# Will this change to a Trainium2 kernel pass its check?

The kernel runs 3 model parts in a row (swinl, fnetl, tinyllama) on the 8 cores of one Trainium2 chip. It is written with Tile and Bass and kept as a source tree under src/, which a build step joins into one file. The check builds it, runs it in the instruction-level simulator with the race detector on, and compares the outputs with a reference. The source before the change passes.

## The change

~~~diff
--- a/src/common/stream.py
+++ b/src/common/stream.py
@@ -1,4 +1,4 @@
-RING = 4
+RING = 8
 HEAD = 10
 PIECE = 4096
 class Stream:
--- a/src/schedule.py
+++ b/src/schedule.py
@@ -70,21 +70,21 @@
     nc.scalar.preload_act_table(ACT.Gelu_apprx_tanh)
     fnetl_loads.channels(k, "sin_d", k.pool_side, k.rank_pool)
     k.stream.until("sin_t", k.exchange.passed())
-    k.stream.pieces(2)
-    warm(k, 3, 4, hot(k, "w_v"))
+    k.stream.pieces(3)
+    warm(k, 2, 4, hot(k, "w_v"))
     consts.one_hot(k, 7)
     tables.spread(k, 2)
     consts.mean8(k, 3)
     warm(k, 3, 4, hot(k, "w_v"))
     inputs.gain(k, 7)
     oproj.begin(k)
-    warm(k, 5, 6, hot(k, "w_v"))
+    warm(k, 4, 6, hot(k, "w_v"))
     mix.transpose(k, 0, 4)
     ln_in.more_columns(k)
-    warm(k, 2, 6, hot(k, "w_v"))
+    warm(k, 1, 6, hot(k, "w_v"))
     oproj.add(k, 0)
     mix.transpose(k, 1, 5)
-    warm(k, 2, 6, hot(k, "w_v"))
+    warm(k, 1, 6, hot(k, "w_v"))
     oproj.add(k, 1)
     mix.transpose(k, 2, 3)
     oproj.residual(k)
@@ -96,14 +96,14 @@
     ln_mid.to_channels(k)
     k.stream.pieces(2, k.exchange.passed())
     tables.transpose(k, (4, 5, 6))
-    warm(k, 6, 7, hot(k, "w_v"))
+    warm(k, 4, 7, hot(k, "w_v"))
     ln_mid.send(k, "d", k.at["h2cg1"])
     k.pe.wait(k.at["w_up1"], k.at["h2cg0_sent"])
-    warm(k, 6, 7, hot(k))
+    warm(k, 4, 7, hot(k))
     mlp.up_pieces(k, (4, 5, 6))
     mlp.down_channels(k, (0, 1, 7))
     ln_mid.send(k, "e")
-    k.stream.pieces(4, k.exchange.passed())
+    k.stream.pieces(3, k.exchange.passed())
     fourier.begin(k)
     mlp.up(k, "d", (4, 5, 6))
     warm(k, 2, 0, hot(k))
@@ -112,18 +112,17 @@
         mlp.down(k, batch, i, n, bank, lane)
 def fnetl_down(k):
     fnetl_mlp.down(k, 2, 2, 4, (k.dve, k.act))
-    k.stream.pieces(3, k.exchange.passed())
     tokens.begin_second(k, 2, 3, 6)
 def fnetl(k):
     dve, act = k.dve, k.act
     both = dve, act
-    k.stream.pieces(2, k.at["x1_1"], k.at["x_got_sent"], *(k.at[f"mix_got{m}_sent"] for m in range(3)))
+    k.stream.pieces(5, k.at["x1_1"], k.at["x_got_sent"], *(k.at[f"mix_got{m}_sent"] for m in range(3)))
     for i in range(3):
         fourier.add(k, i)
-    warm(k, 2, 0, hot(k))
+        warm(k, (4, 4, 1)[i], 0, hot(k))
     fourier.send_rows(k)
     fourier.positions(k, 2, 1, 7, act)
-    warm(k, 2, 0, hot(k))
+    warm(k, 1, 0, hot(k))
     fourier.channels(k, 2, 0, both)
     fourier.send(k, 2)
     k.stream.pieces(4, k.exchange.passed())
@@ -135,44 +134,44 @@
     tokens.add(k, "yf", 2, 3, 6)
     tokens.first(k, 2, 3, 6, lambda: rest_down(k, ("d", 0, 0, 3, act)), tokens.nothing, lambda: rest_down(k, ("d", 0, 1, 7, act), ("d", 1, 0, 3, act)))
     tokens.send_transposed(k, "xT2", "x1hi", "xT2", 2, 3, 2, dve)
-    k.stream.pieces(8, k.exchange.passed())
+    k.stream.pieces(10, k.exchange.passed())
     tokens.low_part(k, 2)
     mlp.up(k, "e", (7, 3, 7))
     tokens.begin_first(k, 0, 2, 2)
     gate_up.fold(k, 0)
     rest_down(k, ("d", 1, 1, 6, dve))
+    k.pe.wait(k.at["xT2_sent"])
+    warm(k, 3, 4, hot(k))
     fnetl_mlp.up(k, "xT2", (4, 5, 0, 1))
     tokens.add(k, "yf", 0, 2, 2)
     tokens.first(k, 0, 2, 2, lambda: fnetl_down(k), lambda: rest_down(k, ("d", 2, 0, 3, act)), lambda: rest_down(k, ("d", 2, 1, 7, act), ("e", 0, 0, 3, act)))
     tokens.send_transposed(k, "xT01", "x1hi", "xT01", 0, 2, 7, dve)
-    mlp.send_parts(k, "d")
+    for a in range(2):
+        tokens.low_part(k, a)
     rest_down(k, ("e", 0, 1, 0, act), ("e", 1, 0, 1, act), ("e", 1, 1, 3, act))
     tokens.add(k, "red2_", 2, 3, 6)
     tokens.second_statistics(k, 2, 3, 6, lambda: mlp.critical_rows(k, 0, 0), tokens.nothing, lambda: mlp.critical_rows(k, 1, 1))
     tokens.second(k, 2, 3, 6)
     tokens.send_transposed(k, "z", "y1o", "xT2", 2, 3, 7, dve)
+    inputs.squares(k)
+    inputs.scale(k, 6)
+    for batch in "de":
+        mlp.send_parts(k, batch)
     k.stream.until("w_dn3_3", k.exchange.passed())
-    mlp.send_parts(k, "e")
-    inputs.squares(k)
-    gate_up.fold(k, 1)
+    gate_up.fold(k, 1, 2)
     fnetl_mlp.up(k, "xT01", (2, 3, 0, 1))
-    inputs.scale(k, 6)
-    gate_up.fold(k, 2)
-    for a in range(2):
-        tokens.low_part(k, a)
 def halves(k, a):
     for n in range(2):
         fnetl_mlp.down_half(k, a, 0, n, (6, 2)[a] + n)
     fnetl_mlp.send(k, a, k.at["z"])
 def tinyllama(k):
     inputs.sort(k)
-    gate_up.fold(k, 3, 4)
+    gate_up.fold(k, 3, 4, 5)
     gate_up.matmuls(k, (0, 1, 2))
     halves(k, 0)
     gate_up.matmuls(k, (3,))
     halves(k, 1)
     gate_up.matmuls(k, (4,))
-    gate_up.fold(k, 5)
     mlp.finish(k, 6, k.at["y0c0"], k.at["y0c1"])
     k.stream.until("w_dn3_5", k.at["y0_0"], k.at["y0_1"])
     mlp.send_rows(k)
~~~

## Review

The diff raises RING from 4 to 8 in src/common/stream.py, changes the counts of four stream.pieces calls and removes a fifth. How does Stream use RING, which semaphores, slots or queues does it index with it, and what does each piece wait for?

~~~text
$ cat -n src/common/stream.py | sed -n '1,80p'
1	RING = 4
2	HEAD = 10
3	PIECE = 4096
4	class Stream:
5	    def __init__(self, k):
6	        self.k, self.n, self.queue, self.begun = k, 0, [], []
7	        self.ring = [k.tc.alloc_semaphore(f"load_{i}") for i in range(RING + HEAD)]
8	    def add(self, loads, piece=PIECE):
9	        for name, dst, src in loads:
10	            rows = dst.shape[1] if len(dst.shape) == 3 else 1
11	            step = rows
12	            while step > 1 and 2 * step * dst.shape[-1] > piece:
13	                step = -(-step // 2)
14	            for lo in range(0, rows, step):
15	                hi = min(lo + step, rows)
16	                part = (dst, src) if rows == 1 else (dst[:, lo:hi, :], src[:, lo:hi, :])
17	                self.queue.append((name if hi == rows else None, *part))
18	    def until(self, last, *after):
19	        self.k.sp.wait(*after)
20	        while self.issue() != last:
21	            pass
22	    def pieces(self, n, *after):
23	        self.k.sp.wait(*after)
24	        for _ in range(n):
25	            self.issue()
26	    def issue(self):
27	        k = self.k
28	        name, dst, src = self.queue.pop(0)
29	        i, turn = (RING + self.n, 0) if self.n < HEAD else ((self.n - HEAD) % RING, (self.n - HEAD) // RING)
30	        self.n += 1
31	        if turn:
32	            k.sp.wait((self.ring[i], 16 * turn))
33	        k.nc.sync.dma_start(out=dst, in_=src).then_inc(self.ring[i], 16)
34	        self.begun.append((self.ring[i], 16 * (turn + 1)))
35	        if name:
36	            assert name not in k.at, name
37	            k.at[name], self.begun = self.begun, []
38	        return name
39	class Side:
40	    def __init__(self, k, lane, name):
41	        self.k, self.lane, self.name, self.n = k, lane, name, 0
42	    def load(self, parts, *after):
43	        sem = self.k.tc.alloc_semaphore(f"{self.name}_{self.n}")
44	        self.n += 1
45	        self.lane.wait(*after)
46	        for dst, src in parts:
47	            self.lane.e.dma_start(out=dst, in_=src).then_inc(sem, 16)
48	        return sem, 16 * len(parts)
~~~

Stream allocates RING + HEAD semaphores, 14 before and 18 now. The hazards are the semaphore supply, a ring count, a destination still live, and sync-queue order. Which lines over src allocate semaphores, define passed, or call pieces, until and stream.add?

~~~text
$ grep -rnE 'alloc_semaphore|def passed|stream\.|Stream\(|RING' src
src/schedule.py:36:        k.stream.add(loads)
src/schedule.py:38:        k.stream.add(loads, 2048)
src/schedule.py:41:    k.stream.until("w_k")
src/schedule.py:43:    k.stream.until("w_v")
src/schedule.py:45:    k.stream.until("w_dn1")
src/schedule.py:72:    k.stream.until("sin_t", k.exchange.passed())
src/schedule.py:73:    k.stream.pieces(2)
src/schedule.py:97:    k.stream.pieces(2, k.exchange.passed())
src/schedule.py:106:    k.stream.pieces(4, k.exchange.passed())
src/schedule.py:115:    k.stream.pieces(3, k.exchange.passed())
src/schedule.py:120:    k.stream.pieces(2, k.at["x1_1"], k.at["x_got_sent"], *(k.at[f"mix_got{m}_sent"] for m in range(3)))
src/schedule.py:129:    k.stream.pieces(4, k.exchange.passed())
src/schedule.py:138:    k.stream.pieces(8, k.exchange.passed())
src/schedule.py:154:    k.stream.until("w_dn3_3", k.exchange.passed())
src/schedule.py:177:    k.stream.until("w_dn3_5", k.at["y0_0"], k.at["y0_1"])
src/common/stream.py:1:RING = 4
src/common/stream.py:7:        self.ring = [k.tc.alloc_semaphore(f"load_{i}") for i in range(RING + HEAD)]
src/common/stream.py:29:        i, turn = (RING + self.n, 0) if self.n < HEAD else ((self.n - HEAD) % RING, (self.n - HEAD) // RING)
src/common/stream.py:43:        sem = self.k.tc.alloc_semaphore(f"{self.name}_{self.n}")
src/common/lanes.py:3:        self.e, self.sem, self.n, self.seen = engine, tc.alloc_semaphore(f"{name}_lane"), 0, {}
src/common/exchange.py:6:        got, sent = tc.alloc_semaphore(f"got_{self.n}", fresh=True), tc.alloc_semaphore(f"sent_{self.n}")
src/common/exchange.py:13:    def passed(self):
src/common/gather.py:8:    got, sent, copied = k.tc.alloc_semaphore(f"{name}_got", fresh=True), k.tc.alloc_semaphore(f"{name}_sent"), k.tc.alloc_semaphore(f"{name}_own")
src/common/kernel.py:14:        self.stream, self.exchange = Stream(self), Exchange(self)
~~~

The grep listed the allocations in stream.py, lanes.py, exchange.py and gather.py, and the stream calls of src/schedule.py, but not their loads. Following those calls: what loads enter the queue and in what order?

~~~text
$ cat -n src/schedule.py | sed -n '1,80p'
1	from src import stores
2	from src.common import consts
3	from src.common.kernel import Kernel
4	from src.common.types import ACT
5	from src.common.warm import warm
6	from src.fnetl import fourier
7	from src.fnetl import loads as fnetl_loads
8	from src.fnetl import mlp as fnetl_mlp
9	from src.fnetl import plan as fnetl_plan
10	from src.fnetl import tables, tokens
11	from src.swinl import attention, ln_in, ln_mid
12	from src.swinl import loads as swinl_loads
13	from src.swinl import mix, mlp, oproj
14	from src.swinl import plan as swinl_plan
15	from src.tinyllama import down, gate_up, inputs
16	from src.tinyllama import loads as tiny_loads
17	from src.tinyllama import plan as tiny_plan
18	def run(tc, ins, outs):
19	    k = Kernel(tc, ins)
20	    k.put_dram(swinl_plan.DRAM + fnetl_plan.DRAM + tiny_plan.DRAM)
21	    for plan in (consts.PLAN, swinl_plan.PLAN, fnetl_plan.PLAN, tiny_plan.PLAN):
22	        k.put(plan)
23	    done = {}
24	    with tc.tile_critical(name="stack", done=done):
25	        start(k)
26	        swinl(k)
27	        fnetl(k)
28	        tinyllama(k)
29	        k.close(done, stores.arrivals(k))
30	    stores.run(k, outs)
31	def hot(k, name="w_up1"):
32	    return k.t[name][:].rearrange("p k c -> p (k c)")[:, :512]
33	def start(k):
34	    nc, t = k.nc, k.t
35	    for loads in (swinl_loads.stream(k), swinl_loads.stream_out(k), swinl_loads.stream_mlp(k), fnetl_loads.stream_tables(k)):
36	        k.stream.add(loads)
37	    for loads in (fnetl_loads.stream(k), tiny_loads.stream_gate_up(k), tiny_loads.stream_down(k)):
38	        k.stream.add(loads, 2048)
39	    nc.scalar.preload_act_table(ACT.Exp)
40	    swinl_loads.small(k)
41	    k.stream.until("w_k")
42	    swinl_loads.tables(k, k.sp_side, 0, 1)
43	    k.stream.until("w_v")
44	    swinl_loads.tables(k, k.sp_side, 1, 2)
45	    k.stream.until("w_dn1")
46	    consts.first(k)
47	    k.pe.wait(k.at["ident"])
48	    warm(k, 46, 7, t["ident"], 128)
49	    ln_in.normalize(k)
50	    ln_in.columns(k)
51	    warm(k, 8, 7, t["ident"], 128)
52	    consts.reversal(k)
53	    k.at["v_ones"] = k.pool.mark(nc.gpsimd.memset(t["v"][:, :, :, 32:33], 1.0))
54	    nc.gpsimd.remote_dma_hostgen_rebase()
55	    ln_in.transposed(k)
56	    ln_in.row_columns(k)
57	    consts.windows(k)
58	    k.rank_pool = nc.gpsimd.partition_id()
59	    swinl_loads.block(k, k.rank_pool)
60	    swinl_loads.small_late(k)
61	    tiny_loads.small(k)
62	    fnetl_loads.small(k)
63	def second_loads(k):
64	    k.pool.wait(k.at["s2"])
65	    fnetl_loads.channels(k, "cos_d", k.pool_side, k.rank_pool)
66	    k.exchange.send("x_got", k.t["x_got"][:], k.t["x_own"][:], k.at["x_own"], rearrange="R (S b) f -> S (R b) f")
67	def swinl(k):
68	    nc = k.nc
69	    attention.run(k, lambda: second_loads(k))
70	    nc.scalar.preload_act_table(ACT.Gelu_apprx_tanh)
71	    fnetl_loads.channels(k, "sin_d", k.pool_side, k.rank_pool)
72	    k.stream.until("sin_t", k.exchange.passed())
73	    k.stream.pieces(2)
74	    warm(k, 3, 4, hot(k, "w_v"))
75	    consts.one_hot(k, 7)
76	    tables.spread(k, 2)
77	    consts.mean8(k, 3)
78	    warm(k, 3, 4, hot(k, "w_v"))
79	    inputs.gain(k, 7)
80	    oproj.begin(k)
~~~

The same grep put def passed at src/common/exchange.py line 13 beside the allocations at line 6, and showed nothing of its body. Three of the five stream.pieces calls that the diff changes or removes take its result as the guard: what does passed return, and does it depend on the place in the program where it is called?

~~~text
$ cat -n src/common/exchange.py | sed -n '1,60p'
1	class Exchange:
2	    def __init__(self, k):
3	        self.k, self.n, self.marks = k, 0, []
4	    def send(self, name, dst, src, *after, **form):
5	        k, tc = self.k, self.k.tc
6	        got, sent = tc.alloc_semaphore(f"got_{self.n}", fresh=True), tc.alloc_semaphore(f"sent_{self.n}")
7	        self.n += 1
8	        k.pool.wait(*after)
9	        i = k.nc.gpsimd.remote_dma_broadcast_einops(dst, src, remote_sem=got, local_sem=sent, **form)
10	        k.at[name] = got, i.ins.remote_sem_inc()
11	        k.at[name + "_sent"] = sent, k.nc.gpsimd.remote_dma_broadcast_local_sem_inc
12	        k.sent.append(k.at[name + "_sent"])
13	    def passed(self):
14	        k = self.k
15	        k.pool.wait(*self.marks)
16	        self.marks = [k.pool.mark(k.nc.gpsimd.memset(k.t["passed"][:], 0.0))]
17	        return self.marks[0]
~~~

passed marks a gpsimd memset, and its place decides; schedule.py lines 34 to 38 gave the queue order: swinl streams, fnetl tables, fnetl weights, then gate_up and down. Where does the tinyllama plan place its streamed tiles?

~~~text
$ cat -n src/tinyllama/plan.py | sed -n '1,60p'
1	from src.common.types import BF16, F32
2	DRAM = [("y2g", [96, 2048], BF16, True)]
3	PLAN = [
4	    ("w_gu", "w_l3", 0, [128, 2, 16, 704], BF16),
5	    ("w_dn3", "w_l3", 45056, [128, 6, 2048], BF16),
6	    ("g_rows", "const", 7168, [16, 128], BF16),
7	    ("g_col", "const", 7424, [128, 16], F32),
8	    ("ms", "const", 7488, [128, 8], F32),
9	    ("rms_own", "w_dft", 32320, [128, 2], F32),
10	    ("rms", "w_dft", 32352, [128, 2], F32),
11	    ("square", "w_dft", 32384, [128, 128], BF16),
12	    ("zT", "w_dft", 17408, [128, 8, 128], BF16),
13	    ("th", "w_dft", 4096, [128, 704], F32),
14	    ("hid3", "w_dft", 6912, [128, 704], BF16),
15	    ("hidT3", "w_in", 4608, [128, 6, 128], BF16),
16	    ("part3", "x2", 23392, [128, 2048], BF16),
17	    ("y2", "w_in", 21248, [96, 256], BF16),
18	    ("gated", "w_dft", 8704, [128, 704], F32),
19	    ("red3", "x2", 17760, [96, 2048], BF16),
20	]
~~~

From the imports in src/schedule.py, the streams come from three loads modules, whose destinations are not yet shown. Which tiles do the tinyllama stream functions load, in which order, and in how many rows per tile, so that pieces can be counted against the calls?

~~~text
$ grep -rnE '.*' src/tinyllama/loads.py
1:from src.swinl.loads import tiled
2:def stream_down(k):
3:    w, src = k.t["w_dn3"], k.ins["tinyllama_w_down"]
4:    return [(f"w_dn3_{m}", w[: min(128, 704 - 128 * m), m, :], src[128 * m : min(128 * m + 128, 704), :]) for m in range(6)]
5:def stream_gate_up(k):
6:    w, out = k.t["w_gu"][:].rearrange("p i (s k) n -> p i s k n", s=2), []
7:    for kt in range(8):
8:        for i, name in enumerate(("gate", "up")):
9:            src = k.ins["tinyllama_w_" + name].rearrange("(s k p) n -> p s k n", s=2, p=128)
10:            out.append((f"gu_{name}{kt}", w[:, i, :, kt, :], src[:, :, kt, :]))
11:    return out
12:def small(k):
13:    k.at["g_rows"] = k.pool_side.load([(k.t["g_rows"][:], k.ins["tinyllama_g_m"].rearrange("(k c) -> k c", c=128))])
~~~

The same queue order begins after the tables with the fnetl weights, and nothing printed shows their destinations. For the calls pieces(3) at line 73 and pieces(5) at line 120: which fnetl tiles are streamed and in which order?

~~~text
$ cat -n src/fnetl/loads.py | sed -n '1,60p'
1	import concourse.bass as bass
2	from src.fnetl.config import NORM_ROWS
3	from src.swinl.loads import runs, tiled
4	def stream_tables(k):
5	    return [(name, k.t["t_rows"][:, j], tiled(k.ins["fnetl_" + name])) for j, name in enumerate(("cos_t", "sin_t"))]
6	def stream(k):
7	    return [("w_up2", k.t["w_up2"][:], tiled(k.ins["fnetl_w_m0up"])), ("w_dn2", k.t["w_dn2"][:], runs(k.ins["fnetl_w_m0down"]))]
8	def channels(k, name, side, rank):
9	    i = ("cos_d", "sin_d").index(name)
10	    rows = k.ins["fnetl_" + name].rearrange("(j q) c -> j q c", q=128)[:, bass.ds(rank * 16, 16), :]
11	    k.at[name] = side.load([(k.t["cs"][:, i, :], rows)])
12	def small(k):
13	    names = ["fnetl_" + n for n in (*NORM_ROWS, "b_m0down")]
14	    parts = [(k.t["rows2"][:, i, :], k.ins[n].rearrange("(h c) -> h c", c=128)) for i, n in enumerate(names)]
15	    parts.append((k.t["b_up2b"][:], k.ins["fnetl_b_m0up"].rearrange("(p k) -> p k", p=128)))
16	    k.at["rows2"] = k.pool_side.load(parts)
~~~

The guards on the calls suggest that some streamed tiles lie over memory that earlier phases used. Following the plan imported at line 14 of src/schedule.py: where do the swinl tiles lie, and which tiles share their bytes?

~~~text
$ cat -n src/swinl/plan.py | sed -n '1,75p'
1	from src.common.types import BF16, F32
2	DRAM = [("y0g", [1024, 784], BF16, False)]
3	PLAN = [
4	    ("w_q", "w_in", 0, [128, 6, 384], BF16),
5	    ("w_k", "w_in", 4608, [128, 6, 384], BF16),
6	    ("w_v", "w_in", 9216, [128, 6, 384], BF16),
7	    ("vtab", "w_in", 13824, [128, 3, 480], BF16),
8	    ("w_o", "w_o", 0, [128, 6, 768], BF16),
9	    ("w_up1", "w_mlp1", 0, [128, 6, 384], BF16),
10	    ("w_dn1", "w_mlp1", 4608, [128, 3, 768], BF16),
11	    ("colb", "const", 1152, [128, 48], BF16),
12	    ("rows", "const", 1248, [6, 128], BF16),
13	    ("cols", "const", 1504, [128, 60], F32),
14	    ("b_o", "const", 1760, [1, 768], BF16),
15	    ("b_dn1", "const", 3296, [1, 768], BF16),
16	    ("st1", "const", 4832, [128, 2, 12], F32),
17	    ("mv1", "const", 4928, [128, 2, 4], F32),
18	    ("mx", "const", 4960, [128, 6, 4], F32),
19	    ("rs", "const", 5056, [128, 3, 8], F32),
20	    ("st2", "const", 5152, [128, 12], F32),
21	    ("mv2", "const", 5216, [128, 4], F32),
22	    ("xw", "w_in", 16704, [128, 2, 768], BF16),
23	    ("p", "w_in", 19776, [128, 2, 4, 256], BF16),
24	    ("xn", "w_l3", 0, [128, 2, 768], BF16),
25	    ("hT", "w_l3", 3072, [128, 6, 256], BF16),
26	    ("qT", "w_l3", 6144, [128, 3, 256], BF16),
27	    ("kT", "w_l3", 7680, [128, 3, 256], BF16),
28	    ("v", "w_l3", 9216, [128, 2, 12, 33], BF16),
29	    ("pT", "w_l3", 25088, [128, 4, 8, 128], BF16),
30	    ("mix", "w_l3", 14912, [128, 3, 2, 128], BF16),
31	    ("mix_got", "w_l3", 17984, [128, 3, 2, 128], BF16),
32	    ("mixT", "w_l3", 19520, [128, 2, 3, 4, 32], BF16),
33	    ("x_own", "w_l3", 33280, [128, 768], BF16),
34	    ("x_got", "w_l3", 21056, [128, 768], BF16),
35	    ("b_v", "w_l3", 24128, [1, 384], BF16),
36	    ("x1", "x2", 0, [128, 768], F32),
37	    ("xn2", "x2", 3072, [128, 768], BF16),
38	    ("y0", "x2", 4608, [128, 768], BF16),
39	    ("h2c", "x2", 6144, [128, 6, 48], BF16),
40	    ("h2de", "x2", 6720, [128, 480], BF16),
41	    ("h2cg", "w_l3", 45056, [128, 8, 6, 48], BF16),
42	    ("hidc", "w_l3", 49664, [128, 3, 3, 128], BF16),
43	    ("partc", "w_l3", 51968, [128, 6, 384], BF16),
44	    ("redc", "w_l3", 56576, [128, 6, 384], BF16),
45	    ("h2deg", "w_in", 0, [128, 8, 480], BF16),
46	    ("red5", "w_l3", 61440, [128, 5, 768], BF16),
47	    ("hidd", "w_in", 7680, [128, 3, 3, 128], BF16),
48	    ("part5", "w_in", 9984, [128, 5, 768], BF16),
49	    ("hide", "x2", 21856, [128, 3, 2, 128], BF16),
50	    ("x1c", "w_o", 0, [128, 768], BF16),
51	]
~~~

The tinyllama plan puts w_gu at w_l3 0 to 45056 and w_dn3 at w_l3 45056, over swinl tiles such as mix, mix_got, x_got, pT and h2cg; the loads give queue order w_up2, w_dn2, gate_up, w_dn3. Where does the fnetl plan, imported at schedule.py line 9, place w_up2, w_dn2 and its other tiles?

~~~text
$ cat -n src/fnetl/plan.py | sed -n '1,75p'
1	from src.common.types import BF16, F32
2	DRAM = [("y1g", [256, 1024], BF16, True)]
3	PLAN = [
4	    ("cs", "w_dft", 0, [128, 2, 1024], BF16),
5	    ("tT", "w_dft", 4096, [128, 3, 2, 384], BF16),
6	    ("t_rows", "w_dft", 8704, [128, 2, 3, 384], BF16),
7	    ("rows2", "x2", 14848, [8, 5, 128], BF16),
8	    ("w_up2", "w_mlp2", 0, [128, 8, 512], BF16),
9	    ("w_dn2", "w_mlp2", 8192, [128, 4, 1024], BF16),
10	    ("gains", "x2", 13824, [128, 4, 128], BF16),
11	    ("b_up2b", "const", 5280, [128, 4], BF16),
12	    ("b_up2", "const", 5312, [128, 4], F32),
13	    ("x1o", "w_dft", 30528, [128, 3, 96], BF16),
14	    ("xs", "w_dft", 29184, [128, 3, 128], BF16),
15	    ("pq", "w_dft", 27648, [128, 2, 384], BF16),
16	    ("xrow", "x2", 7680, [16, 3, 8, 128], BF16),
17	    ("part2", "w_o", 0, [128, 3, 1024], BF16),
18	    ("red2", "w_dft", 13312, [128, 3, 1024], BF16),
19	    ("x1hi", "w_o", 6144, [128, 3, 128], BF16),
20	    ("x1lo", "w_o", 6912, [128, 3, 128], BF16),
21	    ("y1o", "w_o", 7680, [128, 3, 128], BF16),
22	    ("st3", "w_dft", 32128, [128, 3, 6], F32),
23	    ("mv3", "w_dft", 32224, [128, 3, 8], F32),
24	    ("x1f", "w_in", 19200, [128, 3, 128], F32),
25	    ("hid2", "w_dft", 8704, [128, 4, 3, 128], BF16),
26	    ("t1", "w_dft", 11776, [128, 3, 128], F32),
27	    ("xTo", "w_dft", 31104, [128, 3, 128], BF16),
28	    ("xT01", "w_dft", 19456, [128, 8, 2, 128], BF16),
29	    ("xT2", "w_dft", 23552, [128, 8, 128], BF16),
30	    ("z_rows", "out", 7168, [128, 1024], BF16),
31	]
~~~

w_up2 gives 4 pieces and w_dn2 4, so w_gu pieces 1 to 5 now go at line 120 (before 1 and 2), to 9 at 129, to 19 at 138. Hazards: w_gu pieces 3, 4 and 5 over x_got, x_own and xn, many of pieces 6 to 19 over swinl tiles; semaphore supply; moved squares and scale with bank 6. What do squares and scale read, write and wait for?

~~~text
$ cat -n src/tinyllama/inputs.py | sed -n '1,70p'
1	from src.common import norm
2	from src.common.types import ACT, BF16, OP
3	from src.tinyllama.config import EPS
4	def gain(k, bank):
5	    nc, t = k.nc, k.t
6	    k.take(bank)
7	    k.pe.wait(k.at["g_rows"], k.at["ident"])
8	    pt = k.arena.bank(bank, dtype=BF16)[:, :16]
9	    k.dve.wait(k.pe.mark(nc.tensor.transpose(pt, t["g_rows"][:], t["ident"][:16, :16])))
10	    k.at["g_col"] = k.dve.mark(nc.vector.tensor_copy(t["g_col"][:], pt))
11	    k.give([k.at["g_col"]], bank)
12	def sort(k):
13	    nc, t = k.nc, k.t
14	    k.dve.wait(k.at["z"], k.at["v_red2_2"])
15	    for h in range(8):
16	        src = t["xT2"][:, :, 16 * h : 16 * h + 16]
17	        k.at[f"zT{h}"] = k.dve.mark(nc.vector.tensor_copy(t["zT"][:, h, :].rearrange("p (r b) -> p r b", b=16), src))
18	def rows(k, bank):
19	    nc, t = k.nc, k.t
20	    k.take(bank)
21	    k.pe.wait(k.at["zT7"])
22	    out = k.arena.bank(bank, dtype=BF16)
23	    for h in range(8):
24	        inst = nc.tensor.transpose(out[:, 128 * h : 128 * h + 128], t["zT"][:, h, :], t["ident"][:])
25	    k.act.wait(k.pe.mark(inst))
26	    k.at["z_rows"] = k.act.mark(nc.scalar.copy(t["z_rows"][:], out))
27	    k.give([k.at["z_rows"]], bank)
28	def squares(k):
29	    k.act.wait(k.at["y1o2"])
30	    k.at["squares"] = k.act.mark(k.nc.scalar.activation(k.t["square"][:], k.t["y1o"][:, 2, :], ACT.Square, accum_out=k.t["ms"][:, 0:1]))
31	def scale(k, bank):
32	    nc, t = k.nc, k.t
33	    ms, own = t["ms"], t["rms_own"]
34	    k.take(bank)
35	    k.pe.wait(k.at["squares"])
36	    out = k.arena.bank(bank)[:, :1]
37	    m = k.pe.mark(nc.tensor.matmul(out, lhsT=t["mean8"][:], rhs=ms[:, 0:1], start=True, stop=True))
38	    k.dve.wait(m)
39	    m = k.dve.mark(nc.vector.tensor_scalar(out=ms[:, 1:2], in0=out, scalar1=1.0 / 128, scalar2=EPS, op0=OP.mult, op1=OP.add))
40	    k.give([m], bank)
41	    r = norm.rsqrt(k, ms[:, 2:3], ms[:, 1:2], m)
42	    k.dve.wait(r)
43	    k.dve.then(nc.vector.tensor_scalar_mul(own[:, 0:1], ms[:, 2:3], 0.5))
44	    m = k.dve.mark(nc.vector.tensor_tensor(out=own[:, 1:2], in0=ms[:, 2:3], in1=own[:, 0:1], op=OP.mult))
45	    k.exchange.send("rms", t["rms"][:], own[:16, :], m, repeat="R b f -> S (R b) f")
~~~

squares reads y1o row 2 and waits for y1o2 on the act lane, and scale takes and gives bank 6 and sends rms, so both carry their own guards. The diff also groups fold 1 and 2 and brings fold 5 forward. What does gate_up.fold wait for and write, and which pieces do fold and matmuls need?

~~~text
$ cat -n src/tinyllama/gate_up.py | sed -n '1,60p'
1	from src.common.types import ACT, BF16, OP
2	from src.tinyllama.config import CHUNKS
3	BANKS = ((0, 1), (4, 5))
4	def fold(k, *tiles):
5	    nc, w, g = k.nc, k.t["w_gu"], k.t["g_col"]
6	    for kt in tiles:
7	        lo, hi, ready = w[:, :, kt, :], w[:, :, 8 + kt, :], (k.at[f"gu_gate{kt}"], k.at[f"gu_up{kt}"], k.at["g_col"])
8	        k.act.wait(*ready)
9	        scaled = k.act.mark(nc.scalar.activation(hi, hi, ACT.Identity, scale=g[:, 8 + kt : 9 + kt]))
10	        k.dve.wait(*ready)
11	        k.dve.wait(k.dve.mark(nc.vector.tensor_scalar_mul(lo, lo, g[:, kt : kt + 1])), scaled)
12	        k.at[f"w_gu{kt}"] = k.dve.mark(nc.vector.tensor_tensor(out=lo, in0=lo, in1=hi, op=OP.add))
13	def matmuls(k, tiles, chunks=(0, 1)):
14	    nc, t = k.nc, k.t
15	    for c in chunks:
16	        if tiles[0] == 0:
17	            k.take(*BANKS[c])
18	    for kt in tiles:
19	        k.pe.wait(k.at[f"zT{kt}"], k.at[f"w_gu{kt}"])
20	        for c in chunks:
21	            lo, hi = CHUNKS[c]
22	            for i, b in enumerate(BANKS[c]):
23	                inst = nc.tensor.matmul(k.arena.bank(b)[:, : hi - lo], lhsT=t["zT"][:, kt, :], rhs=t["w_gu"][:, i, kt, lo:hi], start=kt == 0, stop=kt == 7)
24	            if kt == 7:
25	                k.at[f"gu{c}"] = k.pe.mark(inst)
26	def silu(k, c):
27	    nc, t = k.nc, k.t
28	    lo, hi = CHUNKS[c]
29	    g, u = (k.arena.bank(b)[:, : hi - lo] for b in BANKS[c])
30	    th, gated = t["th"][:, lo:hi], t["gated"][:, lo:hi]
31	    k.act.wait(k.at[f"gu{c}"], k.at["rms"])
32	    k.dve.wait(k.act.mark(nc.scalar.activation(th, g, ACT.Tanh, scale=t["rms"][:, 0:1])), k.at["rms"])
33	    k.dve.then(nc.vector.scalar_tensor_tensor(out=gated, in0=th, scalar=1.0, in1=g, op0=OP.add, op1=OP.mult))
34	    k.at[f"hid3_{c}"] = k.dve.mark(nc.vector.scalar_tensor_tensor(out=t["hid3"][:, lo:hi], in0=u, scalar=t["rms"][:, 1:2], in1=gated, op0=OP.mult, op1=OP.mult))
35	    k.give([k.at[f"hid3_{c}"]], *BANKS[c])
36	def transpose(k, c, b):
37	    nc, t = k.nc, k.t
38	    lo, hi = CHUNKS[c]
39	    k.take(b)
40	    k.pe.wait(k.at[f"hid3_{c}"])
41	    pt = k.arena.bank(b, dtype=BF16)[:, :384].rearrange("p (k c) -> p k c", c=128)
42	    for j in range(3):
43	        at = lo + 128 * j
44	        w = min(128, hi - at)
45	        inst = nc.tensor.transpose(pt[:w, j, :], t["hid3"][:, at : at + w], t["ident"][:])
46	    k.act.wait(k.pe.mark(inst))
47	    if c == 0:
48	        done = k.act.mark(nc.scalar.copy(t["hidT3"][:, :3, :], pt))
49	    else:
50	        nc.scalar.copy(t["hidT3"][:, 3:5, :], pt[:, :2, :])
51	        done = k.act.mark(nc.scalar.copy(t["hidT3"][:64, 5, :], pt[:64, 2, :]))
52	    k.at[f"hidT3_{c}"] = done
53	    k.give([done], b)
~~~

fold waits for both loads of its row on act and dve, names no bank or pool step, and its loads are queued before w_dn3_3. Left open is the guard x1_1 at schedule.py line 120 for w_gu pieces over swinl tiles. Which lines touch xn, hT, pT, mix, mixT, x_got and x_own, and on which lane is x1 marked?

~~~text
$ grep -rnE 't\["(xn|hT|v|mix|mix_got|mixT|pT|x_own|x_got|b_v)"\]|x1_|at\["x_got|mix_got\{' src/swinl
src/swinl/mix.py:10:    out = t["mix"][:, m].rearrange("p s (h c) -> p s h c", c=32)
src/swinl/mix.py:13:    k.exchange.send(f"mix_got{m}", t["mix_got"][:, m], t["mix"][:, m], k.at[f"mix{m}"], rearrange="R (S b) i c -> S (R b) i c")
src/swinl/mix.py:17:    k.pe.wait(k.at[f"mix_got{m}"])
src/swinl/mix.py:20:        inst = nc.tensor.transpose(pt[:, i, :], t["mix_got"][:, m, i, :], t["ident"][:])
src/swinl/mix.py:24:        dst = t["mixT"][:, :, m, :, 16 * (1 - i) : 16 * (2 - i)].rearrange("p h w b -> p w h b")
src/swinl/ln_mid.py:10:        k.dve.wait(k.at[f"x1_{n}"])
src/swinl/ln_in.py:26:    x, xn, ready = t["xw"], t["xn"], []
src/swinl/ln_in.py:43:            m = nc.tensor.transpose(banks[kt // 4][:, kt % 4, 128 * i : 128 * i + 128], t["xn"][:, i, :].rearrange("p (c k) -> p k c", k=6)[:, kt, :], t["ident"][:])
src/swinl/ln_in.py:49:        k.at[f"hT{kt}"] = k.dve.mark(nc.vector.tensor_scalar(out=t["hT"][:, kt, :], in0=banks[0][:, kt, :], scalar1=col(k, "g_a", kt), scalar2=col(k, "b_a", kt), op0=OP.mult, op1=OP.add))
src/swinl/ln_in.py:51:        k.at[f"hT{kt}"] = k.act.mark(nc.scalar.activation(t["hT"][:, kt, :], banks[1][:, kt - 4, :], ACT.Identity, bias=col(k, "b_a", kt), scale=col(k, "g_a", kt)))
src/swinl/attention.py:64:        done.append(copy(k, lane, k.t["pT"][:, p % 4, part], k.arena.bank(bank, dtype=BF16).rearrange("p (j c) -> p j c", c=128)[:, part]))
src/swinl/attention.py:79:                inst = nc.tensor.matmul(out[:, slot, h % 4, :], lhsT=t["pT"][:, p % 4, 4 * j + 2 * kt + slot, :], rhs=t["v"][:, kt, h, :], start=kt == 0, stop=kt == 1)
src/swinl/loads.py:28:    k.at["b_v"] = k.act_side.load([(t["b_v"][:], ins["swinl_b_v"][:].unsqueeze(0))])
src/swinl/loads.py:31:    k.at["x_own"] = k.pool_side.load([(k.t["x_own"][:], k.ins["swinl_x"][bass.ds((rank % 2) * 128, 128), :])], *after)
src/swinl/qkv.py:11:        inst = nc.tensor.matmul(out, lhsT=t[w][:, kt, 128 * m : 128 * m + 128], rhs=t["hT"][:, kt, :], start=i == 0, stop=i == 5)
src/swinl/qkv.py:38:    k.pe.wait(k.at["w_v"], k.at["b_v"], k.at["ones"])
src/swinl/qkv.py:40:    nc.tensor.matmul(out, lhsT=t["ones"][:], rhs=t["b_v"][:, c].unsqueeze(1).to_broadcast([1, 2, 128]), start=True, stop=False, skip_group_check=True)
src/swinl/qkv.py:43:            inst = nc.tensor.matmul(out[:, i, :], lhsT=t["hT"][:, kt, 128 * i : 128 * i + 128], rhs=t["w_v"][:, kt, c], start=False, stop=kt == 5, skip_group_check=True)
src/swinl/qkv.py:48:    k.at[f"v{m}"] = copy(k, lane, k.t["v"][:, :, 4 * m : 4 * m + 4, :32], src)
src/swinl/oproj.py:14:                lhsT=t["mixT"][:, h, m].rearrange("p w j -> p (w j)"),
src/swinl/oproj.py:20:            k.at[f"x1_{n}"] = k.pe.mark(inst)
src/swinl/oproj.py:23:    k.pe.wait(k.at["x_got"])
src/swinl/oproj.py:25:        nc.tensor.matmul(k.arena.bank(n)[:, :384], lhsT=t["ident"][:], rhs=t["x_got"][:, 384 * n : 384 * n + 384], start=False, stop=False)
~~~

The last result showed x1_1 marked on the pe lane after the output projection, with the touches of xn, hT, pT, mix_got, mixT, x_got and b_v in src/swinl read by pe or feeding its products. Nothing printed shows the semaphore supply or tokens.low_part.

## Verdict

1. The change lets eight ring loads be outstanding, issues pieces earlier, and moves fold, squares, scale, low_part and send_parts. 2. stream.py lines 29 to 34 take slot, turn and wait from the same RING, and each piece waits for the earlier increment of its slot, so the counts stay ordered. 3. w_up2 and w_dn2 make 4 + 4 pieces. The running totals at schedule.py lines 120, 129 and 138 become 13, 17 and 27, so w_gu pieces 5, 9 and 19 are the last ones there. 4. Many of the w_gu pieces up to 19 lie over swinl tiles below w_l3 45056, such as xn, hT, pT, mix_got and x_got. Line 120 waits for x1_1, a pe mark (oproj.py line 20) behind the transposes and matmuls that read them, and for the sends of x_got and mix. This weighs most and comes out closed for the tiles seen. 5. w_dn3 pieces over partc and redc stay in the until call, whose passed mark (exchange.py lines 13 to 17) now stands behind more pool work, not less. 5. fold waits for its own loads, queued before w_dn3_3; it names no pool step, and no cycle is seen. scale takes and gives bank 6 and waits for squares, which waits for y1o2. 7. Still open: the supply for four more semaphores, low_part's body, and the waits inside send_parts. All three are likely harmless.

Forecast: passes.

## The check

~~~text
tile_stack_swinl_fnetl_tinyllama.py: 37 modules, 1596 lines
Relative error of output 0 in the simulator: 4.289e-03
Relative error of output 1 in the simulator: 5.457e-03
Relative error of output 2 in the simulator: 6.954e-03
1 passed
~~~

## What the pass rests on

The check passed with all three outputs close to the reference. The choice under study is the wait at stream.py lines 31 and 32, which orders two loads that increment one ring semaphore. Where does lib/concourse say when increments of one semaphore count as a semaphore race?

~~~text
$ grep -rnE 'SemaphoreRace|[Ss]emaphore race' lib/concourse
(library or docs, not printed)
~~~

The grep pointed to line 42 of race_detector.pyi and to race_detector.py, without giving a rule for increments there. Following that stub: does it describe which pairs of increments and waits the detector refuses, and whether two dma_starts of one queue count as ordered?

~~~text
$ cat -n lib/concourse/race_detector.pyi | sed -n '1,75p'
(library or docs, not printed)
~~~

The stub names SemaphoreRace as a kind of RaceCondition but describes no rule for increments, so those lines left the ordering of two loads on one queue open. Is a reused ring semaphore still safe when the wait for its earlier load is taken away?

With RING at 8, the load eight places later increments the same ring semaphore by 16. Lines 31 and 32 of src/common/stream.py make the sync engine wait for the earlier load before it begins the later one. Without them both loads can be in flight, and a consumer that waits for 16 can be met by increments of a load other than its own. The race detector should refuse such a wait as a semaphore race.

~~~diff
--- a/src/common/stream.py
+++ b/src/common/stream.py
@@ -28,8 +28,6 @@
         name, dst, src = self.queue.pop(0)
         i, turn = (RING + self.n, 0) if self.n < HEAD else ((self.n - HEAD) % RING, (self.n - HEAD) // RING)
         self.n += 1
-        if turn:
-            k.sp.wait((self.ring[i], 16 * turn))
         k.nc.sync.dma_start(out=dst, in_=src).then_inc(self.ring[i], 16)
         self.begun.append((self.ring[i], 16 * (turn + 1)))
         if name:
~~~

The build likely succeeds and the run stops with SemaphoreRace on one of the load ring semaphores, since two loads on the sync queue increment it with no wait between them.

~~~text
tile_stack_swinl_fnetl_tinyllama.py: 37 modules, 1594 lines
E   concourse.bass_interp.WorkerRaceCondition: Worker process crashed during simulation: 4 (exit code 1)
E   Worker 4 raised bass_rust.SemaphoreRace: PE (I-834) waits for semaphore $106 load_0 >= 16, which can be met by SP (I-224) (incremented it to 16) and also by SP (I-784) (incremented it to 32): on hardware the wait may pass after either.
1 failed
~~~

## Why

In src/common/stream.py, slot, turn and wait all follow RING, so with RING at 8 the sync engine still waits for the earlier load of a ring semaphore, where there is one, before it begins the next load there. With lines 31 and 32 taken out, worker 4 raised SemaphoreRace: the PE wait for load_0 >= 16 could be met by two SP increments, to 16 and to 32. That bears out the ring wait alone. No run isolates the x1_1 guard at src/schedule.py line 120, the passed marks or the moved calls. In these runs the kernel passed where each load on a reused ring semaphore waited for the earlier load there, and failed with SemaphoreRace where that wait was gone.

Read before the verdict: src/common/stream.py:1-80, src/schedule.py:1-80, src/common/exchange.py:1-60, src/tinyllama/plan.py:1-60, src/fnetl/loads.py:1-60, src/swinl/plan.py:1-75, src/fnetl/plan.py:1-75, src/tinyllama/inputs.py:1-70, src/tinyllama/gate_up.py:1-60.
